# Will this change to a Trainium2 kernel pass its check?

The kernel runs 3 model parts in a row (gemma, jetmoe, whisper) on the 8 cores of one Trainium2 chip. It is written with Tile and Bass and kept as a source tree under src/, which a build step joins into one file. The check builds it, runs it in the instruction-level simulator with the race detector on, and compares the outputs with a reference. The source before the change passes.

## The change

~~~diff
--- a/src/gemma/body.py
+++ b/src/gemma/body.py
@@ -5,7 +5,7 @@
 from src.common.vectors import one_plus
 from src.gemma.attention import attend
 from src.gemma.config import KD, NT
-from src.gemma.down import down, finish, send_x1
+from src.gemma.down import down, finish, make_gain, send_x1
 from src.gemma.loads import (
     load_attention, load_columns, load_down, load_first_group, load_gate_up, load_owned_gain,
 )
@@ -34,7 +34,6 @@
     received = [*k.k_raw, *k.v, *k.mixT, *k.rows.values(), *k.h_main, *k.h_rest]
     k.ex = open_exchange(k, received, 24, 6, "a")
     load_attention(k)
-    load_owned_gain(k)
     load_first_group(k, "w_gate", None)
     k.c.make_ones()
     load_tables(k)
@@ -73,6 +72,7 @@
     play(k, order, STAGES, steps)
     load_gate_up(k, 2, None)
     load_down(k)
+    load_owned_gain(k)
     play(k, "u3 s2* u2* u3 s3 u3 s3* u3*", STAGES, steps)
     k.ex.settle()
     k.free("w0", "mix")
@@ -85,16 +85,17 @@
         between(n)
 def output(k, between):
     k.output_tiles()
+    make_gain(k)
     k.ex_out = open_exchange(k, [k.x1_own, *k.got, *k.next], 2 * NT + 1, 4, "c")
     send_x1(k)
     ends = [finish(k, t) for t in range(NT)]
     for t in range(NT):
-        down(k, t, lambda: run(ends[t - 1], 1) if t else None)
-        if t:
-            run(ends[t - 1])
+        down(k, t, {1: ends[t - 2 : t - 1], 2: ends[t - 1 : t]} if t else {})
         between(t)
-    run(ends[-1], 1)
+    run(ends[NT - 2])
     between(NT)
-    run(ends[-1])
-    k.ex_out.settle()
+    run(ends[NT - 1], 1)
+    between(NT + 1)
+    run(ends[NT - 1])
+    between(NT + 2)
 
--- a/src/gemma/down.py
+++ b/src/gemma/down.py
@@ -1,13 +1,17 @@
 import concourse.bass as bass
 from src.common.exchange import hand_over_blocks
-from src.common.hw import ACT, ALU, AX, DVE, P, ts
+from src.common.hw import ACT, ALU, DVE, P, ts
 from src.common.norms import power
+from src.common.order import run
 from src.common.products import accumulate, combine, product, scaled_sum, take
-from src.gemma.config import CHUNKS, D, EPS, FC, NT, OWN
+from src.common.vectors import one_plus
+from src.gemma.config import CHUNKS, COLS, D, EPS, FC, NT, OWN
 TAKES = (DVE, ACT, DVE, ACT, ACT)
 def send_x1(k):
     k.ex_out.scatter_rows(k.x1_own[:], k.x1[:])
-def down(k, t, meanwhile):
+def make_gain(k):
+    k.g_m2 = one_plus(k, "late", "g_m2", k.g_m2_raw[:], [P, COLS])
+def down(k, t, beside):
     part = k.parts[t % 2]
     if t >= 2:
         k.ex_out.release(part)
@@ -15,19 +19,24 @@
         y = k.psum("y2", [P, hi - lo], turn=len(CHUNKS) * t + c)
         accumulate(k.nc, y[:], [(k.hid[t, n // 3][:, n % 3, :], k.w_down[n][:, lo:hi]) for n in range(FC // P)])
         take(k.nc, TAKES[c], part[:, lo:hi], y[:])
-        if c == 2:
-            meanwhile()
+        for end in beside.get(c, ()):
+            run(end, 1)
     k.ex_out.scatter_blocks(k.got[t][:], part[:])
 def finish(k, t):
-    nc, r = k.nc, k.r[t]
-    nc.vector.tensor_reduce(out=k.y2[:], in_=k.got[t][:].rearrange("p r f -> p f r"), axis=AX, op=ALU.add)
+    nc, r, got, pair = k.nc, k.r[t], k.got[t], k.pair
+    combine(nc, got[:, 0:4, :], got[:, 0:4, :], got[:, 4:8, :], ALU.add)
+    combine(nc, pair[:], got[:, 0:2, :], got[:, 2:4, :], ALU.add)
+    combine(nc, k.y2[:], pair[:, 0, :], pair[:, 1, :], ALU.add)
     nc.vector.tensor_tensor_reduce(
         out=k.rows_out[t][:], in0=k.y2[:], in1=k.y2[:], scale=1.0 / D, scalar=0.0, op0=ALU.mult, op1=ALU.add,
         accum_out=r[:, 8:9],
     )
     combine(nc, k.y2[:], k.y2[:], k.g_m2[:], ALU.mult)
     yield
-    ps, how = (k.psum("sum_y2", [P, 1])[:], {}) if k.spare is None else (k.spare, dict(start=False, skip_group_check=True))
+    if k.spare is None:
+        ps, how = k.psum("sum_y2", [P, 1])[:], {}
+    else:
+        ps, how = k.spare[:, t : t + 1], dict(start=False, skip_group_check=True)
     product(nc, ps, k.same[:].rearrange("p c i -> p (c i)"), r[:, 8:9], **how)
     nc.vector.tensor_scalar_add(r[:, 4:5], ps, EPS)
     power(nc, r[:, 5:6], r[:, 4:5], k.c.minus_half[:])
@@ -36,6 +45,7 @@
 def store(k, t):
     k.stream.store((k.out[ts(t, P), :], k.next[t][:]))
 def keep_own(k, rank):
+    k.nc.gpsimd.memset(k.own[:], 0.0)
     for t in range(NT):
         k.stream.store((k.own[32 * t : 32 * t + OWN, :], k.out[bass.ds(rank * OWN + t * P, OWN), :]))
 
--- a/src/gemma/layer.py
+++ b/src/gemma/layer.py
@@ -22,7 +22,7 @@
         self.wo = tile("wo", "wo", [P, 16, COLS])
         self.xs = tile("mid", "xs", [P, NT, COLS])
         self.g2_raw = tile("w1", "g2_raw", [1, COLS])
-        self.g_m2_raw = tile("w1", "g_m2_raw", [P, COLS])
+        self.g_m2_raw = tile("rows", "g_m2_raw", [P, COLS])
         self.gm_raw = tile("mid", "gm_raw", [P, 2])
         self.gr_raw = tile("mid", "gr_raw", [16, 2])
         self.w_rest = {name: tile("wr", f"{name}_rest", [P, 2, FC]) for name in ("w_gate", "w_up")}
@@ -86,7 +86,7 @@
         self.x1_own = tile("x1_own", "x1_own", [P, NT, COLS])
         self.got = [tile("got", f"got{t}", [P, N_CORES, COLS]) for t in range(NT)]
         self.parts = [tile("parts", f"part{i}", [P, D]) for i in range(2)]
-        self.y2 = tile("sums", "y2", [P, COLS], F32)
+        self.y2, self.pair = tile("sums", "y2", [P, COLS], F32), tile("pair", "pair", [P, 2, COLS], F32)
         self.next = [tile("next", f"next{t}", [P, D]) for t in range(NT)]
         self.rows_out = [tile("rows", f"row_out{t}", [P, COLS]) for t in range(NT)]
         token = tile("rows", "token", [P, OWN], F32)
@@ -99,5 +99,4 @@
     def own_tile(self):
         self.free("w_down", "hid")
         self.own = self.tile("own", "own", [P, D])
-        self.nc.gpsimd.memset(self.own[:], 0.0)
 
--- a/src/gemma/oproj.py
+++ b/src/gemma/oproj.py
@@ -5,7 +5,6 @@
 from src.gemma.config import COLS, EPS, ROOT_D
 def make_gains(k):
     k.g_a2 = one_plus(k, "mid", "g_a2", spread(k, k.g2_raw[:], "gain_a")[:], [P, COLS])
-    k.g_m2 = one_plus(k, "late", "g_m2", k.g_m2_raw[:], [P, COLS])
     k.gm = one_plus(k, "mid", "gm", k.gm_raw[:], [P, 2])
     k.gr = one_plus(k, "mid", "gr", k.gr_raw[:], [16, 2])
 def mine(k, t, n):
--- a/src/gemma/plan.py
+++ b/src/gemma/plan.py
@@ -17,6 +17,7 @@
     x1_own=area("D2", 15872, 2304),
     hid=area("E"),
     sums=area("C", 2 * SLOT, 1152),
+    pair=area("H2", 0, 2304),
     got=area("F"),
     parts=area("G"),
     own=area("D0", 0, 4608),
--- a/src/jetmoe/body.py
+++ b/src/jetmoe/body.py
@@ -31,9 +31,14 @@
 )
 def take_tile(k, b):
     play(k, f"squares:{b} transpose:{b} gather:{b} take:{b}{':1' * (b == TB - 1)}", STAGES)
-def shared_tiles(k):
-    order = f"norms:0:{TB - 1} preload:silu products:0 activate:0 products:1 activate:1 products:2 activate:2"
-    play(k, order, STAGES)
+def early_tiles(k, step):
+    order = (
+        "squares:0 transpose:0 gather:0 take:0",
+        "squares:1 transpose:1 gather:1 take:1 norms:0:2 preload:silu products:0",
+        "activate:0",
+        "squares:2 transpose:2 gather:2 take:2 norms:2:3 products:1 activate:1 products:2 activate:2",
+    )
+    play(k, order[step], STAGES)
 def last_tile(k):
     take_tile(k, TB - 1)
     play(k, f"norms:{TB - 1}:{TB} prepare_scales scales gathered:{ND - 1}:{ND}", STAGES)
--- a/src/jetmoe/dispatch.py
+++ b/src/jetmoe/dispatch.py
@@ -25,8 +25,8 @@
         take_blocks(k.nc, which, k.xT[:, js, ts(b, P)], half_bank(k, h), k.gT[:, js], wide=which == DVE)
 def gathered(k):
     return Sums(k.bank[1:], spans(ND + 2, PER_BANK), CAP, STRIDE)
-def spare_column(k):
-    return gathered(k)[ND + 1][:, 0:1]
+def spare_columns(k):
+    return gathered(k)[ND + 1]
 def gather_tile(k, b):
     sums, x = gathered(k), feature_blocks(k.x[b], ND)
     for j in range(ND):
--- a/src/schedule.py
+++ b/src/schedule.py
@@ -7,7 +7,7 @@
 from src.jetmoe import body as jetmoe_body
 from src.jetmoe.combine import store as store_moe
 from src.jetmoe.config import D as MOE_WIDTH, TB
-from src.jetmoe.dispatch import spare_column
+from src.jetmoe.dispatch import spare_columns
 from src.jetmoe.layer import Jetmoe
 from src.jetmoe.loads import load_gates, load_shared, load_shared_down
 from src.jetmoe.route import route
@@ -29,12 +29,13 @@
         routing = route(moe)
         gemma_body.other_units(gemma, beside_units(moe, routing))
         gemma_body.output(gemma, beside_output(gemma, moe, routing))
-        jetmoe_body.shared_tiles(moe)
         jetmoe_body.last_tile(moe)
-        for t in (NT - 2, NT - 1):
+        for t in (NT - 1, NT - 2):
             store_rows(gemma, t)
+        feed(moe, (3,))
         keep_own(gemma, gemma.program.rank(SP))
-        gemma.free("late", "rows", "sums", "got", "parts", "x1_own")
+        gemma.ex_out.settle()
+        gemma.free("late", "rows", "sums", "pair", "got", "parts", "x1_own")
         jetmoe_body.connect(moe, [P, TEXT_WIDTH])
         jetmoe_body.shared_expert(moe)
         moe.free("ws")
@@ -73,17 +74,14 @@
         elif t == 2:
             store_rows(gemma, 0)
         elif t == NT - 1:
+            store_rows(gemma, 1)
             gemma.own_tile()
-            feed(moe, (3,))
-            store_rows(gemma, 1)
             moe.x = [tile[:, 0:MOE_WIDTH] for tile in gemma.next]
             moe.x_own = gemma.own
             moe.input_tiles()
-            jetmoe_body.take_tile(moe, 0)
-            jetmoe_body.take_tile(moe, 1)
-            gemma.spare = spare_column(moe)
-        else:
-            jetmoe_body.take_tile(moe, 2)
+            gemma.spare = spare_columns(moe)
+        if t >= NT - 1:
+            jetmoe_body.early_tiles(moe, t - NT + 1)
     return between
 def beside_sums(moe, text):
     def between(batch):
~~~

## Review

The diff moves the memset of k.own, adds the tile pair, widens k.spare from one column to several and moves load_owned_gain. The hunks of src/schedule.py hold the order of the calls around output; the move of load_owned_gain is in src/gemma/body.py. Which stages surround output, own_tile, the spare columns and the final frees, and on which calls of between do they fall?

~~~text
$ cat -n src/schedule.py | sed -n '14,92p'
14	from src.whisper import body as whisper_body
15	from src.whisper.config import D as TEXT_WIDTH, T as TEXT_TOKENS
16	from src.whisper.layer import Whisper
17	from src.whisper.loads import next_loads
18	def schedule(program):
19	    with program.tc.manual_schedule():
20	        gemma = Gemma(program, program.outs[0])
21	        gemma_body.prologue(gemma)
22	        gemma_body.attention(gemma)
23	        moe = Jetmoe(program, program.outs[1], program.outs[0][:, 0:MOE_WIDTH])
24	        load_gates(moe)
25	        gemma_body.projection_and_norm(gemma)
26	        gemma_body.first_units(gemma)
27	        load_shared(moe)
28	        feed(moe, range(4, 9))
29	        routing = route(moe)
30	        gemma_body.other_units(gemma, beside_units(moe, routing))
31	        gemma_body.output(gemma, beside_output(gemma, moe, routing))
32	        jetmoe_body.shared_tiles(moe)
33	        jetmoe_body.last_tile(moe)
34	        for t in (NT - 2, NT - 1):
35	            store_rows(gemma, t)
36	        keep_own(gemma, gemma.program.rank(SP))
37	        gemma.free("late", "rows", "sums", "got", "parts", "x1_own")
38	        jetmoe_body.connect(moe, [P, TEXT_WIDTH])
39	        jetmoe_body.shared_expert(moe)
40	        moe.free("ws")
41	        feed(moe, (9, 10), range(9, len(moe.ring.pieces)))
42	        gemma.free("next")
43	        moe.routed_tiles()
44	    jetmoe_body.routed_expert(moe)
45	    text = Whisper(program, program.outs[2], moe.following[0:TEXT_TOKENS, :])
46	    with program.tc.manual_schedule():
47	        jetmoe_body.down_and_sums(moe, beside_sums(moe, text))
48	        gemma.map.close()
49	        moe.map.let_go()
50	        moe.free(*(region for region in moe.map.regions if region not in ("near", "next")))
51	        whisper_body.token_path(text, lambda: store_moe(moe))
52	def feed(moe, slots, pieces=None):
53	    moe.slots(*slots)
54	    moe.ring.feed(f"ring{slots[0]}", pieces or slots)
55	def beside_units(moe, routing):
56	    def between(n):
57	        if n == NT:
58	            moe.program.rank(POOL)
59	        elif n == 2 * NT:
60	            feed(moe, (0,))
61	            load_shared_down(moe)
62	        elif n > 2 * NT:
63	            run(routing, 1)
64	    return between
65	def beside_output(gemma, moe, routing):
66	    def between(t):
67	        if t == 0:
68	            feed(moe, (1, 2))
69	            moe.program.rank(SP)
70	            run(routing, 1)
71	        elif t == 1:
72	            run(routing)
73	        elif t == 2:
74	            store_rows(gemma, 0)
75	        elif t == NT - 1:
76	            gemma.own_tile()
77	            feed(moe, (3,))
78	            store_rows(gemma, 1)
79	            moe.x = [tile[:, 0:MOE_WIDTH] for tile in gemma.next]
80	            moe.x_own = gemma.own
81	            moe.input_tiles()
82	            jetmoe_body.take_tile(moe, 0)
83	            jetmoe_body.take_tile(moe, 1)
84	            gemma.spare = spare_column(moe)
85	        else:
86	            jetmoe_body.take_tile(moe, 2)
87	    return between
88	def beside_sums(moe, text):
89	    def between(batch):
90	        if batch == -1:
91	            whisper_body.first_stages(text)
92	        elif batch == 2:
~~~

The listing answered the order: own_tile and input_tiles come at between(NT - 1), and the frees of late, rows, sums, got and parts after keep_own. Open hazards so far: the columns behind k.spare, used by start=False; the bytes of pair, g_m2_raw and own; ex_out.settle after stores. For the first, which slices of the gathered sums are written, with which start flags, and what clears them?

~~~text
$ cat -n src/jetmoe/dispatch.py | sed -n '1,75p'
1	from src.common.hw import ACT, ALU, BF16, DVE, F32, P, ts
2	from src.common.norms import power, square_sum
3	from src.common.products import accumulate, take, take_blocks, transpose_all
4	from src.common.ring import Sums, spans
5	from src.common.sync import no_wait
6	from src.common.vectors import feature_blocks, split_high_low
7	from src.jetmoe.config import CAP, D, EPS, ND, PER_BANK, STRIDE, TB
8	def sum_squares(k, b):
9	    junk = k.hT[:].rearrange("p j s -> p (j s)")[:, 0:D]
10	    k.squares.append(square_sum(k.nc, k.x[b], k.ssq[:, b : b + 1], junk))
11	def norm_scales(k, first, end):
12	    tiles = slice(first, end)
13	    k.nc.vector.tensor_scalar(
14	        out=k.ssq[:, tiles], in0=k.ssq[:, tiles], scalar1=1.0 / D, scalar2=EPS, op0=ALU.mult, op1=ALU.add
15	    )
16	    power(k.nc, k.rstd[:, tiles], k.ssq[:, tiles], k.c.minus_half[:].to_broadcast([P, end - first]))
17	def half_bank(k, h):
18	    return k.bank[(0, 7)[h]][:].bitcast(BF16).rearrange("p (j t) -> p j t", j=ND // 2)
19	def transpose_tile(k, b):
20	    x = feature_blocks(k.x[b], ND)
21	    transpose_all(k.nc, k.c.ident[:], [(half_bank(k, j // 8)[:, j % 8, :], x[:, j, :]) for j in range(ND)])
22	def evacuate_tile(k, b, *act):
23	    for h in range(2):
24	        js, which = ts(h, ND // 2), ACT if h in act else DVE
25	        take_blocks(k.nc, which, k.xT[:, js, ts(b, P)], half_bank(k, h), k.gT[:, js], wide=which == DVE)
26	def gathered(k):
27	    return Sums(k.bank[1:], spans(ND + 2, PER_BANK), CAP, STRIDE)
28	def spare_column(k):
29	    return gathered(k)[ND + 1][:, 0:1]
30	def gather_tile(k, b):
31	    sums, x = gathered(k), feature_blocks(k.x[b], ND)
32	    for j in range(ND):
33	        k.nc.tensor.matmul(
34	            sums[j], x[:, j, :], k.pick[:, b, :],
35	            start=b == 0 and sums.opens(j), stop=b == TB - 1, skip_group_check=True,
36	        )
37	def slot_scales_prepare(k):
38	    terms = [k.small(name, [P, TB]) for name in ("rs_hi", "rs_lo")]
39	    split_high_low(k.nc, [term[:] for term in terms], k.rstd[:])
40	    k.rs_wide = k.small("rs_wide", [P, 2, TB, P])
41	    for n, term in enumerate(terms):
42	        take(k.nc, DVE, k.rs_wide[:, n], term[:].rearrange("p (b o) -> p b o", o=1).to_broadcast([P, TB, P]))
43	def slot_scales(k):
44	    out = gathered(k)[ND + 1]
45	    accumulate(k.nc, out, [(k.rs_wide[:, n // TB, n % TB, :], k.pick[:, n % TB, :]) for n in range(2 * TB)])
46	    k.slot_rstd = k.small("slot_rstd", [P, CAP], F32)
47	    take(k.nc, DVE, k.slot_rstd[:], out)
48	def evacuate_gathered(k, js, signal=None):
49	    for j in js:
50	        done = k.nc.vector.scalar_tensor_tensor(
51	            k.hT[:, j, :], gathered(k)[j], k.gT[:, j : j + 1], k.slot_rstd[:], ALU.mult, ALU.mult
52	        )
53	        if signal is not None:
54	            done.then_inc(signal, 1)
55	            continue
56	        for square in k.squares:
57	            no_wait(k.tc, done, square, "the slots' scales come from the squares already")
~~~

Those lines answered in part: gather_tile opens a bank only at b == 0 through sums.opens(j), and slot_scales writes the same ND + 1 slice later; the bank-clearing rule is still open. From the plan and layer hunks, the new pair area H2 and the rows region of g_m2_raw come next. Which bytes do H2, rows, late and D0 cover, and which other regions share them?

~~~text
$ cat -n src/gemma/plan.py | sed -n '1,70p'
1	from src.common.arena import SLOT, area
2	REGIONS = dict(
3	    late=area("A", 0, 4416),
4	    rows=area("B"),
5	    mid=area("C"),
6	    x=area("D0"),
7	    xT=area("D1"),
8	    w_in=area("D2"),
9	    mix=area("D3"),
10	    wo=area("E"),
11	    h2=area("F"),
12	    wr=area("G"),
13	    w0=area("H0"),
14	    w1=area("H1"),
15	    w2=area("H2"),
16	    w_down=area("D0 D1 D2", 0, 41472),
17	    x1_own=area("D2", 15872, 2304),
18	    hid=area("E"),
19	    sums=area("C", 2 * SLOT, 1152),
20	    got=area("F"),
21	    parts=area("G"),
22	    own=area("D0", 0, 4608),
23	    next=area("H2", 4736, 18432),
24	)
25	BANKS = dict(
26	    xT=(0, 1, 6), rot=7, k=2, v=3, q=(4, 5), scores=6, pT=1, mix=7,
27	    gain_a=7, row=1, y=(2, 3), sum_y=0, sum_x=6, x1T=0, r2=6,
28	    gate=(4, 2), up=(5, 3),
29	    gate_pipe=(0, 2, 4), up_pipe=(1, 3, 5),
30	    y2=(0, 1, 2, 3, 4, 5), sum_y2=7,
31	)
~~~

The plan, with its hunk, answered: pair takes bytes 0 to 2304 of H2, below next at 4736, w2 covers H2 whole, own starts at D0 byte 0 and w_down covers D0. From area and SLOT in that listing: which regions are placed by area, and does one of them lie in H2 below 4736, in A, B or D0?

~~~text
$ grep -rnE 'area\(|^SLOT|SLOT =|def (free|let_go|close|tile|slots|open|psum|small|settle|release)\(|\.free\(|make_gain|g_m2|memset\(' src
src/jetmoe/body.py:104:    k.free("hs_all")
src/jetmoe/body.py:111:    k.free(*(f"slot{i}" for i in range(k.ring.n)))
src/jetmoe/layer.py:16:    def small(self, name, shape, dtype=BF16):
src/jetmoe/layer.py:18:    def slots(self, *numbers):
src/jetmoe/layer.py:29:        self.free("gates")
src/jetmoe/layer.py:45:        self.free("xT")
src/jetmoe/overflow.py:15:    pool.memset(k.groups[:, N_CORES:N], 1.0)
src/jetmoe/overflow.py:44:    k.free("dense", "dense_w")
src/jetmoe/overflow.py:49:    def tile(name, shape, dtype=BF16, region="dense"):
src/jetmoe/overflow.py:66:    dve.memset(s["eps"], EPS)
src/jetmoe/overflow.py:112:    k.nc.vector.memset(k.x_own[:], 0.0)
src/jetmoe/overflow.py:113:    k.nc.vector.memset(k.weigh[:], 0.0)
src/jetmoe/route.py:21:    pool.memset(k.before[:], 1.0)
src/jetmoe/route.py:24:    pool.memset(k.pick_own[:], 0.0)
src/jetmoe/route.py:62:    nc.vector.memset(run[:, 0, :], 0.0)
src/jetmoe/plan.py:4:    gates=area("A", 4416, 160),
src/jetmoe/plan.py:5:    small=area("H1", 0, 2 * SLOT),
src/jetmoe/plan.py:6:    ws=area("D2", 4608, 11264),
src/jetmoe/plan.py:7:    hT=area("D0", 4768 + SLOT, 5376),
src/jetmoe/plan.py:8:    last=area("C", 2 * SLOT, 1056),
src/jetmoe/plan.py:9:    more=area("H2", 4096, 640),
src/jetmoe/plan.py:10:    xT=area("D1", 0, 16384),
src/jetmoe/plan.py:11:    hsT=area("D1", 16384, 2048),
src/jetmoe/plan.py:12:    s_send=area("D2", 2 * SLOT, 2048),
src/jetmoe/plan.py:13:    hs_all=area("F", 0, 11264),
src/jetmoe/plan.py:14:    next=area("F", 11264, 2560),
src/jetmoe/plan.py:15:    s_recv=area("H2", 0, 4096),
src/jetmoe/plan.py:16:    y_recv=area("A B", 0, 8192),
src/jetmoe/plan.py:17:    near=area("E", 0, 8704),
src/jetmoe/plan.py:18:    sg=area("H2", 4736, 14784),
src/jetmoe/plan.py:19:    hid=area("D1", 0, 7392),
src/jetmoe/plan.py:20:    yw=area("D1", 7392, 8192),
src/jetmoe/plan.py:21:    y_send=area("F G", 13920, 8192),
src/jetmoe/plan.py:22:    slot0=area("H1", 2 * SLOT, SLOT),
src/jetmoe/plan.py:23:    slot1=area("C", 0, SLOT),
src/jetmoe/plan.py:24:    slot2=area("C", SLOT, SLOT),
src/jetmoe/plan.py:25:    slot3=area("D0", 4768, SLOT),
src/jetmoe/plan.py:26:    slot4=area("D3", 0, SLOT),
src/jetmoe/plan.py:27:    slot5=area("D3", SLOT, SLOT),
src/jetmoe/plan.py:28:    slot6=area("H0", 0, SLOT),
(134 lines in all)
~~~

The list showed s_recv in H2 from 0 to 4096, across the bytes of pair at 0 to 2304, hT in D0 from 4768 plus SLOT, and slot3 at D0 4768; own ends at 4608 in the Gemma plan printed before. Following s_recv and slot3 into the layer that the list names: when does moe create s_recv, hT, xT, more and slot3, relative to input_tiles and connect?

~~~text
$ cat -n src/jetmoe/layer.py | sed -n '1,75p'
1	from src.common.hw import BF16, F32, N_BANKS, N_CORES, P
2	from src.common.program import Layer
3	from src.common.ring import Ring
4	from src.common.sync import Signals
5	from src.jetmoe.config import (
6	    BATCHES, CAP, D, DSL, FSJ, FSL, IN_SBUF, ND, NF, N_GROUPS, OWN, PIECE, RING, T, TB, batch_width,
7	)
8	from src.jetmoe.loads import weight_pieces
9	from src.jetmoe.plan import BANKS, REGIONS
10	class Jetmoe(Layer):
11	    def __init__(self, program, out, x_rows):
12	        super().__init__(program, "jetmoe", out, REGIONS, BANKS)
13	        self.x, self.x_rows, self.x_own = None, x_rows, None
14	        self.p = Pipeline(self)
15	        self.ring = Ring(program, RING, weight_pieces(self.ins))
16	    def small(self, name, shape, dtype=BF16):
17	        return self.tile("small", name, shape, dtype)
18	    def slots(self, *numbers):
19	        self.ring.slots |= {i: self.tile(f"slot{i}", f"ring{i}", [P, PIECE]) for i in numbers}
20	    def input_tiles(self):
21	        self.hT = self.tile("hT", "hT", [P, ND, CAP])
22	        self.xT = self.tile("xT", "xT", [P, ND, T])
23	        self.bank = self.map.hold(range(N_BANKS), [P, 512])
24	        self.ssq, self.rstd = self.small("ssq", [P, TB], F32), self.small("rstd", [P, TB], F32)
25	        self.squares = []
26	        self.sg_s = self.small("sg_s", [P, FSL], F32)
27	        self.hs = [self.tile(region, f"hs{b}", [P, FSL]) for b, region in enumerate(("small", "small", "more"))]
28	    def received_tiles(self, following):
29	        self.free("gates")
30	        self.following = self.tile("next", "next_x", following)
31	        tile = self.tile
32	        self.hs_all = tile("hs_all", "hs_all", [P, FSJ, T])
33	        self.s_recv = tile("s_recv", "s_recv", [OWN, D])
34	        self.y_recv = [tile("y_recv", f"y_recv{i}", [P, 2, batch_width(i)]) for i in range(len(BATCHES))]
35	        self.near, self.far = [], []
36	        for i, in_sbuf in enumerate(IN_SBUF):
37	            n, rows = batch_width(i), T - in_sbuf * OWN
38	            self.near.append(tile("near", f"near{i}", [P, in_sbuf // 2, n]))
39	            self.far.append(self.nc.dram_tensor(f"far{i}", [rows, n], BF16) if rows else None)
40	        self.hsT = tile("hsT", "hsT", [P, 2, T])
41	        self.hs_last = tile("last", "hs_last", [P, FSL])
42	        self.sg_last = tile("last", "sg_last", [P, FSL], F32)
43	        self.s_send = tile("s_send", "s_send", [P, TB, DSL])
44	    def routed_tiles(self):
45	        self.free("xT")
46	        self.sg = self.tile("sg", "sg", [P, NF, CAP], F32)
47	        self.hid = self.tile("hid", "hid", [P, NF, CAP])
48	        self.yw = self.tile("yw", "yw", [P, ND, 2, N_CORES, 16])
49	        self.y_send = [self.tile("y_send", f"y_send{i}", [P, 2, batch_width(i)]) for i in range(len(BATCHES))]
50	class Pipeline(Signals):
51	    def __init__(self, k):
52	        names = ("started", "tile3", "blocks", "gated", "upped", "filled", "summed", "taken", "sent", "spent")
53	        super().__init__(k.sems, *names, **dict.fromkeys(("full", "cut", "turned", "rows"), N_GROUPS))
~~~

From the early_tiles hunk of src/jetmoe/body.py: which stages do squares, norms, products and activate name?

~~~text
$ cat -n src/jetmoe/body.py | sed -n '1,80p'
1	from src.common.exchange import open_exchange
2	from src.common.hw import ACT, AF, DVE, N_BANKS, N_CORES, P
3	from src.common.order import play
4	from src.common.ring import Reader
5	from src.common.sync import section
6	from src.jetmoe.combine import collect, finish_sums, hand_on, send_rows, start_sums
7	from src.jetmoe.config import (
8	    BATCHES, BLOCKS_BEFORE, COMPLETE, DOWN, E, ND, N_GROUPS, N_PIECES, SEND_BEHIND, SENDS, TB,
9	)
10	from src.jetmoe.dispatch import (
11	    evacuate_gathered, evacuate_tile, gather_tile, norm_scales, slot_scales, slot_scales_prepare, sum_squares,
12	    transpose_tile,
13	)
14	from src.jetmoe.down import copy_rows, cut_windows, down_pieces, turn_windows
15	from src.jetmoe.overflow import recompute_dense
16	from src.jetmoe.route import load_slots_in_use, load_window_starts
17	from src.jetmoe.routed import (
18	    Projection, activate_gate, gate_projection, multiply_up, up_projection_rest, up_projection_start,
19	)
20	from src.jetmoe.shared import (
21	    shared_activate, shared_gather_send, shared_products, shared_rows_exchange, shared_turn, take_shared_rows,
22	)
23	def preload(k, function):
24	    k.nc.scalar.preload_act_table(dict(silu=AF.Silu)[function])
25	def gathered_blocks(k, first, end):
26	    evacuate_gathered(k, range(first, end))
27	STAGES = dict(
28	    preload=preload, squares=sum_squares, transpose=transpose_tile, gather=gather_tile, take=evacuate_tile,
29	    norms=norm_scales, prepare_scales=slot_scales_prepare, scales=slot_scales, gathered=gathered_blocks,
30	    products=shared_products, activate=shared_activate, turn=shared_turn, load_slots=load_slots_in_use,
31	)
32	def take_tile(k, b):
33	    play(k, f"squares:{b} transpose:{b} gather:{b} take:{b}{':1' * (b == TB - 1)}", STAGES)
34	def shared_tiles(k):
35	    order = f"norms:0:{TB - 1} preload:silu products:0 activate:0 products:1 activate:1 products:2 activate:2"
36	    play(k, order, STAGES)
37	def last_tile(k):
38	    take_tile(k, TB - 1)
39	    play(k, f"norms:{TB - 1}:{TB} prepare_scales scales gathered:{ND - 1}:{ND}", STAGES)
40	def connect(k, following):
41	    k.received_tiles(following)
42	    remote = [k.hs_all, k.s_recv, *k.y_recv, *k.near, k.following]
43	    remote += [far[:, :] for far in k.far if far is not None]
44	    k.ex = open_exchange(k, remote, SENDS, 7, "a", patient=False)
45	def shared_expert(k):
46	    order = f"""
47	        products:3 turn:0 gathered:0:4 turn:1 load_slots gathered:4:8 turn:2 gathered:8:{BLOCKS_BEFORE}
48	    """
49	    play(k, order, STAGES)
50	def gate_section(k, p):
51	    nc = k.nc
52	    with section(k.tc, "gate") as done:
53	        k.shape_reg = nc.tensor.shape_register(0)
54	        nc.tensor.move_shape([k.shape_reg], [[(1, k.n_slots)]])
55	        shared_activate(k, TB - 1, p)
56	        evacuate_gathered(k, range(BLOCKS_BEFORE, ND - 1), signal=p.blocks)
57	        gate_projection(k, p)
58	        activate_gate(k, p)
59	        used = [k.hsT, k.hs_last, k.sg_last, k.rstd, k.c.ident, k.sg, k.hT, k.gT, k.slot_rstd, *k.bank]
60	        done(p.tile3, 4, *used, *k.ring.read())
61	def up_start_section(k, p):
62	    with section(k.tc, "up_start") as done:
63	        p.up = Projection(k, p, 1)
64	        up_projection_start(k, p)
65	        done(p.started, 1, k.hT, *k.bank, *k.ring.read())
66	def up_section(k, p):
67	    with section(k.tc, "up") as done:
68	        up_projection_rest(k, p)
69	        take_shared_rows(k, p)
70	        multiply_up(k, p)
71	        done(p.sent, TB, k.s_send, k.hs_all, k.wsd)
72	        done(p.summed, TB, k.hid, k.c.zeros, *k.bank, *k.ring.read())
73	        done(p.upped, N_BANKS, k.sg, k.hT)
74	def down_section(k, p):
75	    with section(k.tc, "down") as done:
76	        for i, groups in enumerate(BATCHES):
77	            done(p.rows[groups[-1]], 2, k.y_send[i])
78	        done(p.rows[N_GROUPS - 1], 2, k.yw, k.c.ident, k.hid, *k.bank)
79	        for n, i in enumerate(k.ring.last_pieces()):
80	            done(p.spent, n + 1, k.ring.slots[i % k.ring.n])
~~~

The layer lines answered: s_recv arises in received_tiles under connect, after pair is freed, and input_tiles holds the whole set of banks. The diff puts norms and products in early_tiles; products:0 now precedes the last k.spare product, while products:1 and products:2 follow it. Following shared_products and Sums: which banks do they use, and how wide is the ND + 1 slice?

~~~text
$ grep -rnE 'def shared_products|def shared_activate|bank\[|^(ND|CAP|STRIDE|PER_BANK|TB|NT|T|D|OWN|COLS|CHUNKS|RING) =|CAP, |STRIDE|PER_BANK|def opens|def spans|class Sums|def hold|sg_s|k\.hs\[|def accumulate|def product|def store|def one_plus' src
src/jetmoe/dispatch.py:7:from src.jetmoe.config import CAP, D, EPS, ND, PER_BANK, STRIDE, TB
src/jetmoe/dispatch.py:18:    return k.bank[(0, 7)[h]][:].bitcast(BF16).rearrange("p (j t) -> p j t", j=ND // 2)
src/jetmoe/dispatch.py:27:    return Sums(k.bank[1:], spans(ND + 2, PER_BANK), CAP, STRIDE)
src/jetmoe/down.py:5:from src.jetmoe.config import CAP, COMPLETE, DOWN, GROUPS, NF, N_GROUPS, PER_BANK, STRIDE, WIN, in_batch
src/jetmoe/down.py:9:    return Sums(k.bank, DOWN_BANKS, CAP, STRIDE)
src/jetmoe/down.py:23:            need = max(sums.find(blk)[0], fb // PER_BANK) + 1
src/jetmoe/down.py:47:        tb = k.bank[b][:].bitcast(BF16)
src/jetmoe/down.py:56:    src, dst = k.bank[TURN_BANKS[g][u]][:].bitcast(BF16)[:, 0 : n * P], k.y_send[i][:, u, at : at + n * P]
src/jetmoe/config.py:2:T = 512
src/jetmoe/config.py:3:TB = T // P
src/jetmoe/config.py:4:D = 2048
src/jetmoe/config.py:5:ND = D // P
src/jetmoe/config.py:12:OWN = T // N_CORES
src/jetmoe/config.py:15:CAP = 168
src/jetmoe/config.py:17:STRIDE = 170
src/jetmoe/config.py:18:PER_BANK = 3
src/jetmoe/config.py:23:RING = 11
src/jetmoe/layer.py:6:    BATCHES, CAP, D, DSL, FSJ, FSL, IN_SBUF, ND, NF, N_GROUPS, OWN, PIECE, RING, T, TB, batch_width,
src/jetmoe/layer.py:26:        self.sg_s = self.small("sg_s", [P, FSL], F32)
src/jetmoe/overflow.py:8:from src.jetmoe.config import CAP, D, E, EPS, ND, NF, OWN, ROWS, T, TB, WIN
src/jetmoe/overflow.py:71:        tb = k.bank[j % 2][:].bitcast(BF16)[:, 0:P]
src/jetmoe/overflow.py:80:        ps = k.bank[2 * m + 2][:, 0:P]
src/jetmoe/overflow.py:89:    ps = k.bank[6 + c % 2][:, 0:CHUNK]
src/jetmoe/overflow.py:103:        ps = k.bank[c][0:OWN, :]
src/jetmoe/route.py:5:from src.jetmoe.config import CAP, E, ND, OWN, TB, WIN
src/jetmoe/shared.py:3:from src.jetmoe.config import DSL, FSA, FSB, FSJ, FSL, ND, STRIDE, TB
src/jetmoe/shared.py:5:    return k.bank[(0, 7)[b % 2]]
src/jetmoe/shared.py:6:def shared_products(k, b):
src/jetmoe/shared.py:9:def shared_activate(k, b, p=None):
src/jetmoe/shared.py:14:    sg, hs = (k.sg_s, k.hs[b]) if p is None else (k.sg_last, k.hs_last)
src/jetmoe/shared.py:15:    act = nc.scalar.activation(sg[:], bank[:, 0:FSL], AF.Silu, scale=rs)
src/jetmoe/shared.py:20:        hs[:].rearrange("p (j i) -> p j i", j=FSJ), by_block(bank[:, FSL : 2 * FSL]), rs, by_block(sg[:]),
src/jetmoe/shared.py:26:    return k.bank[6][:].bitcast(BF16)[:, 2 * (STRIDE + 2) : 2 * (STRIDE + 2) + 2 * P]
src/jetmoe/shared.py:28:    nc, tb, hs = k.nc, turned_place(k), k.hs[b] if p is None else k.hs_last
src/jetmoe/shared.py:51:    return k.bank[N_BANKS - 1][:, 512 - DSL : 512]
src/jetmoe/routed.py:6:    BLOCKS_BEFORE, BLOCKS_PER_PIECE, CAP, ND, NF, N_PIECES, PER_BANK, STRIDE, TB, UP_START,
src/jetmoe/routed.py:29:    return Sums(k.bank, spans(NF, PER_BANK), CAP, STRIDE)
src/jetmoe/routed.py:32:    cuts = (0, 4 * PER_BANK, 6 * PER_BANK, NF)
src/jetmoe/routed.py:41:    freed_by_act = {(0, PER_BANK * b): lambda b=b: wait(p.gated, b + 1) for b in range(N_BANKS)}
src/jetmoe/combine.py:12:        yield slice(at + n * width, at + (n + 1) * width), k.bank[b][0:OWN, 0:width], which
(61 lines in all)
~~~

Those lines answered: products alternate between banks 0 and 7, PER_BANK 3 over ND 16 plus 2 spans puts slice 17 in bank 6 beside j = 15, and CAP is 168, so columns 2 and 3 fit. From the g_m2_raw hunk in src/gemma/layer.py: what lies in region rows with it, and when are w2 and mid freed against output_tiles?

~~~text
$ cat -n src/gemma/layer.py | sed -n '14,93p'
14	    def weight_tiles(self):
15	        tile = self.tile
16	        self.ga_raw = tile("mid", "ga_raw", [P, KD])
17	        self.rot_raw = tile("w1", "rot_raw", [P, 2, NT, P])
18	        self.x = [tile("x", f"x{t}", [P, D]) for t in range(NT)]
19	        self.wq = tile("w_in", "wq", [P, KD, HD])
20	        self.wk = tile("w_in", "wk", [P, KD, P])
21	        self.wv = tile("w_in", "wv", [P, KD, P])
22	        self.wo = tile("wo", "wo", [P, 16, COLS])
23	        self.xs = tile("mid", "xs", [P, NT, COLS])
24	        self.g2_raw = tile("w1", "g2_raw", [1, COLS])
25	        self.g_m2_raw = tile("w1", "g_m2_raw", [P, COLS])
26	        self.gm_raw = tile("mid", "gm_raw", [P, 2])
27	        self.gr_raw = tile("mid", "gr_raw", [16, 2])
28	        self.w_rest = {name: tile("wr", f"{name}_rest", [P, 2, FC]) for name in ("w_gate", "w_up")}
29	        for name in ("w_gate", "w_up"):
30	            self.keep_columns(name, 0, tile("w0", f"{name}0", [P, 16, 384]))
31	    def keep_columns(self, name, g, w):
32	        self.w_all[name, g], self.w_main[name, g] = w, [w[:, :, P * j : P * j + P] for j in range(3)]
33	    def attention_tiles(self):
34	        tile = self.tile
35	        self.xT = [tile("xT", f"xT{u}", [P, KD, 256]) for u in range(2)]
36	        self.mixT = [tile("mix", f"mixT{t}", [P, N_CORES, 2, P]) for t in range(NT)]
37	        self.h_main = [tile("h2", f"h_main{t}", [P, 16, P]) for t in range(NT)]
38	        self.h_rest = [tile("h2", f"h_rest{t}", [P, 2, P]) for t in range(NT)]
39	        self.cs = tile("w1", "cs", [P, 3, T])
40	        self.rot = tile("w1", "rot", [P, 2, NT, P])
41	        self.k_mine = [tile("w2", f"k_mine{u}", [P, 256]) for u in range(2)]
42	        self.v_mine = [tile("w2", f"v_mine{u}", [P, 2, P]) for u in range(2)]
43	        self.k_raw = [tile("w1", f"k_raw{u}", [P, 2, 256]) for u in range(2)]
44	        self.kT = [tile("w1", f"kT{u}", [P, 2, 256]) for u in range(2)]
45	        self.v = [tile("w1", f"v{u}", [P, 2, 2, P]) for u in range(2)]
46	        self.tmp_k = [tile("w1", f"tmp_k{i}", [P, 2, 256]) for i in range(2)]
47	        self.tmp_q = [tile("w1", f"tmp_q{i}", [P, 2, P]) for i in range(2)]
48	        self.q_raw = [tile("w1", f"q_raw{i}", [P, 2, P]) for i in range(2)]
49	        self.qT = [tile("w2", f"qT{t}", [P, 2, P]) for t in range(NT)]
50	        self.mix = [tile("w2", f"mix{t}", [P, 2, P]) for t in range(NT)]
51	        self.att = [
52	            {
53	                "th": tile("w2", f"th{i}", [P, 384], F32),
54	                "p": tile("w2", f"p{i}", [P, 384]),
55	                "pT": tile("w2", f"pT{i}", [P, 3, P]),
56	                "st": tile("mid", f"st{i}", [P, 8], F32),
57	            }
58	            for i in range(2)
59	        ]
60	        self.yg = [tile("w2", f"yg{t}", [P, COLS], F32) for t in range(NT)]
61	        self.junk = tile("late", "junk", [P, COLS])
62	        self.junk_x = tile("w2", "junk_x", [P, D])
63	        for name in ("sx", "sx_eps", "ra"):
64	            setattr(self, name, tile("mid", name, [P, NT], F32))
65	    def mlp_tiles(self):
66	        tile = self.tile
67	        self.row = {n: tile("mid", f"row_{n}", [P, P], F32) for n in "yx"}
68	        self.rows = {n: tile("mid", f"rows_{n}", [P, P], F32) for n in "yx"}
69	        self.r = [tile("late", f"r{t}", [P, 9], F32) for t in range(NT)]
70	        self.x1 = tile("late", "x1", [P, NT, COLS])
71	        self.x1T = [(tile("mid", f"x1T{t}", [P, 2, P]), tile("mid", f"x1r{t}", [16, 2, P])) for t in range(NT)]
72	        self.r2 = tile("mid", "r2", [P, NT, P], F32)
73	        self.diag = tile("mid", "diag", [P, P], F32)
74	        gate = tile("mid", "gate", [P, 3, P], F32)
75	        self.gu = [
76	            {"gate": gate, "gelu": tile("mid", f"gelu{i}", [P, 3, P]), "up": tile("mid", f"up{i}", [P, 3, P])}
77	            for i in range(2)
78	        ]
79	    def hidden_tiles(self):
80	        self.free("wo", "x", "xT", "w_in")
81	        self.hid = {(t, g): self.tile("hid", f"hid{t}{g}", [P, 3, P]) for t in range(NT) for g in range(NG)}
82	        self.w_down = [self.tile("w_down", f"w_down{n}", [P, D]) for n in range(FC // P)]
83	    def output_tiles(self):
84	        self.free("h2", "w2", "wr", "mid")
85	        tile = self.tile
86	        self.x1_own = tile("x1_own", "x1_own", [P, NT, COLS])
87	        self.got = [tile("got", f"got{t}", [P, N_CORES, COLS]) for t in range(NT)]
88	        self.parts = [tile("parts", f"part{i}", [P, D]) for i in range(2)]
89	        self.y2 = tile("sums", "y2", [P, COLS], F32)
90	        self.next = [tile("next", f"next{t}", [P, D]) for t in range(NT)]
91	        self.rows_out = [tile("rows", f"row_out{t}", [P, COLS]) for t in range(NT)]
92	        token = tile("rows", "token", [P, OWN], F32)
93	        self.nc.vector.tensor_reduce(
~~~

The layer answered: output_tiles frees h2, w2, wr and mid before it creates got, y2, next and token, so pair follows the release of w2, and in the lines printed rows holds four row_out tiles and token beside g_m2_raw. From settle in the diff and area in the plan: where are settle and release, and how large is B?

~~~text
$ grep -rnE 'SLOT\b.*=|AREAS|"B"|\bB=|"A"|def load_owned_gain|g_m2_raw|def settle|def release|wait_ge|sem_clear|\.clear\(|def combine|def one_plus|patient|def scatter_|def store|gpsimd\.(wait|memset|dma|sem)|def accumulate|def product' src/common
src/common/sync.py:34:        on.wait_ge(completed, first + n + 1)
src/common/products.py:3:def accumulate(nc, out, pairs, start=True, stop=True, **how):
src/common/products.py:8:def product(nc, out, lhsT, rhs, **how):
src/common/products.py:39:def combine(nc, dst, a, b, op):
src/common/arena.py:5:SLOT = 8192
src/common/arena.py:6:AREAS = dict(
src/common/arena.py:9:    B=3840,
src/common/arena.py:23:    order, names = list(AREAS), names.split()
src/common/arena.py:26:    whole = sum(AREAS[name] for name in names)
src/common/arena.py:29:    return sum(AREAS[name] for name in order[:first]) + at, size
src/common/arena.py:30:assert sum(AREAS.values()) <= SBUF_BYTES
src/common/arena.py:42:    def release(self, owner):
src/common/stream.py:29:                        sync.wait_ge(*pieces[i - in_flight(i)])
src/common/stream.py:39:    def store(self, *pieces, which=SP):
src/common/stream.py:47:                self.nc.gpsimd.dma_start(out=dst, in_=src).then_inc(sem, 16)
src/common/order.py:30:    def settle(self):
src/common/vectors.py:15:def one_plus(k, region, name, raw, shape):
src/common/ring.py:20:                    sync.wait_ge(self.freed, i - self.n + 1)
src/common/ring.py:27:        engine.wait_ge(self.fed[i % self.n], 16 * (i // self.n + 1))
src/common/exchange.py:5:def open_exchange(k, outs, sends, lanes, stream, patient=True):
src/common/exchange.py:11:    return Exchange(k.tc, block, n - sends - lanes, sends, patient)
src/common/exchange.py:13:    def __init__(self, tc, block, spare, sends, patient):
src/common/exchange.py:14:        self.tc, self.block, self.patient = tc, block, patient
src/common/exchange.py:25:            while self.patient and any(u[0] is lane for u in self.unread):
src/common/exchange.py:49:    def scatter_rows(self, dst, src, **how):
src/common/exchange.py:52:    def scatter_blocks(self, dst, src, **how):
src/common/exchange.py:92:    def release(self, tile):
src/common/exchange.py:95:    def settle(self):
~~~

The list answered the size, B=3840 in src/common/arena.py line 9, and named src/common/exchange.py lines 92 and 95 for release and settle, whose waits those single lines did not show. Following ex_out there: what are lanes, when is a lane reused, and how is a first read of got made to wait?

~~~text
$ cat -n src/common/exchange.py | sed -n '1,80p'
1	from concourse.kernels.custom_comms import collective
2	from src.common.hw import ALL, ALU, N_CORES, POOL
3	from src.common.topology import arms, increments_to_root
4	RING = 34
5	def open_exchange(k, outs, sends, lanes, stream, patient=True):
6	    program = k.program
7	    n = sends + lanes if program.exchanges else RING
8	    assert sends + lanes <= RING
9	    program.exchanges += 1
10	    block = k.tc.collective(replica_groups=ALL, shared_outs=[o[:] for o in outs], sems=n, stream=stream)
11	    return Exchange(k.tc, block, n - sends - lanes, sends, patient)
12	class Exchange:
13	    def __init__(self, tc, block, spare, sends, patient):
14	        self.tc, self.block, self.patient = tc, block, patient
15	        self.cc = block.__enter__()
16	        slots = list(self.cc.sems)[spare:]
17	        self.arrivals, self.lanes = slots[:sends], slots[sends:]
18	        self.unread = []
19	        self.rooted = []
20	    def _begin(self, tracked):
21	        lane = None
22	        if tracked:
23	            lane = self.lanes.pop(0)
24	            self.lanes.append(lane)
25	            while self.patient and any(u[0] is lane for u in self.unread):
26	                self._settle_oldest()
27	        return self.arrivals.pop(0), lane
28	    def _sent(self, lane=None, count=0, srcs=()):
29	        if lane is not None:
30	            self.unread.append((lane, count, list(srcs)))
31	        if self.block is not None:
32	            self.block.__exit__(None, None, None)
33	            self.block = None
34	    def everyone(self, dst, src, repeat=None, tracked=True, later=False, **pattern):
35	        arrived, lane = self._begin(tracked)
36	        if repeat is not None:
37	            pattern["repeat"] = repeat
38	        inc = self.cc.remote_dma_broadcast_einops(dst, src, remote_sem=arrived, local_sem=lane, **pattern)
39	        self._sent(lane, self.tc.nc.gpsimd.remote_dma_broadcast_local_sem_inc, [src])
40	        if later:
41	            return arrived, inc, dst
42	        self.arrive((arrived, inc, dst))
43	    def gather(self, dst, src):
44	        self.everyone(dst, src, _pattern("R p -> S p R", src))
45	    def gather_rows(self, dst, src):
46	        self.everyone(dst, src, _pattern("R p -> S (R p)", src))
47	    def scatter(self, dst, src, **how):
48	        return self.everyone(dst, src, rearrange=_pattern("R (S i) -> S i R", src), **how)
49	    def scatter_rows(self, dst, src, **how):
50	        sizes = dict(i=src.shape[0] // N_CORES)
51	        return self.everyone(dst, src, rearrange=_pattern("R (S i) -> S (R i)", src), sizes=sizes, **how)
52	    def scatter_blocks(self, dst, src, **how):
53	        i, blocks = src.shape[0] // N_CORES, src.rearrange("p (c f) -> p c f", c=N_CORES)
54	        return self.everyone(dst, blocks, rearrange="R (S i) c f -> S (c i) R f", sizes=dict(i=i), **how)
55	    def arrive(self, arrival):
56	        slot, inc, dst = arrival
57	        self.cc.wait_inc(slot, inc, acquire=[dst])
58	    def pair(self, moves):
59	        arrived, lane = self._begin(True)
60	        share = 16 // len(moves(0))
61	        for core in arms(self.tc, [POOL]):
62	            self.cc.remote_dma_fused(
63	                [
64	                    core.transfer(core.rank ^ flip, range(n * share, (n + 1) * share), pieces, arrived)
65	                    for n, (flip, pieces) in enumerate(moves(core.rank % 2))
66	                ],
67	                local_sem=lane,
68	            )
69	        every = [piece for parity in range(2) for _, pieces in moves(parity) for piece in pieces]
70	        self._sent(lane, 16, [src for _, src in every])
71	        self.cc.wait_inc(arrived, 16, acquire=[dst for dst, _ in every])
72	    def to_root(self, slot, src, landing, tracked=True, last=False):
73	        arrived, lane = self._begin(tracked)
74	        self.rooted += [(lane, src)] * tracked
75	        for core in arms(self.tc, [POOL]):
76	            if not core.rank:
77	                self.cc.wait_inc(arrived, increments_to_root(), acquire=landing)
78	                continue
79	            mask = core.engines_to(0)
80	            self.cc.remote_dma(
~~~

Those lines answered: in a patient exchange, _begin settles the oldest sends while the lane it hands out has unread ones; everyone, unless later is set, calls wait_inc with its destination as the acquired buffer; and settle itself stands outside the lines read. The remaining heavy risk is the column of k.spare in bank 6 with start=False. What do the pages on PSUM and matmul say about start, stop and the cleared state of a bank?

~~~text
$ grep -rnE 'pending|zero region|zero_region|start=(True|False)|start flag|accumulat.*(bank|start|stop)|skip_group_check' docs
(library or docs, not printed)
~~~

The pages answered through the lines of docs/trainium-docs/memories/02-psum.md: a start clears written-bits, leaving the other data alone, over the whole bank in the partition quadrants that its matmul writes; a stop changes no bit; and a start=False matmul replaces what stands where the bit is clear. Still open: the steps of finish per run, waits waived with no_wait that the new order could expose, early readers of own, and the load stream of g_m2_raw. What do their lines show?

~~~text
$ grep -rnE 'no_wait\(|g_m2_raw|def load_owned_gain|gather_rows\(|in_flight|def run\(|for _ in range\(|next\(.*None|^    yield|x_own\b|k\.own\b|def rank' src
src/jetmoe/dispatch.py:57:            no_wait(k.tc, done, square, "the slots' scales come from the squares already")
src/jetmoe/layer.py:13:        self.x, self.x_rows, self.x_own = None, x_rows, None
src/jetmoe/overflow.py:112:    k.nc.vector.memset(k.x_own[:], 0.0)
src/jetmoe/route.py:35:    yield
src/jetmoe/route.py:38:    yield
src/jetmoe/route.py:45:    yield
src/jetmoe/route.py:55:    yield
src/jetmoe/routed.py:17:    def run(self, order, before=()):
src/jetmoe/combine.py:14:    return [(k.pick_own[:], k.x_own[:, cols]), (k.c.ident[0:OWN, 0:OWN], k.s_recv[:, cols])]
src/whisper/mlp.py:102:    no_wait(k.tc, own, k.mark["cleared"], "ordered through rstd")
src/whisper/vectors.py:69:        k.own = k.tile("tokens", "own", [80, 2, 7], F32)
src/whisper/vectors.py:70:        return None, lambda: take(nc, DVE, k.own[:], ps[:])
src/whisper/columns.py:11:    nc, own = k.nc, lambda m, n: k.own[:, m, n : n + 1]
src/whisper/columns.py:21:    return res, scaled, k.own[:, :, gain], final
src/whisper/loads.py:52:    k.stream.section("ld_whisper2", k.next_loads, after=after, in_flight=lambda i: IN_FLIGHT)
src/schedule.py:80:            moe.x_own = gemma.own
src/gemma/down.py:29:    yield
src/gemma/down.py:40:        k.stream.store((k.own[32 * t : 32 * t + OWN, :], k.out[bass.ds(rank * OWN + t * P, OWN), :]))
src/gemma/layer.py:25:        self.g_m2_raw = tile("w1", "g_m2_raw", [P, COLS])
src/gemma/attention.py:24:    yield
src/gemma/attention.py:27:    yield
src/gemma/loads.py:30:def load_owned_gain(k):
src/gemma/loads.py:32:        (k.g_m2_raw[ts(c, OWN), :], row(k.ins["g_m2"][ts(c, COLS)]).to_broadcast([OWN, COLS])) for c in range(N_CORES)
src/gemma/loads.py:34:    k.stream.section("ld_g_m2", [Load([k.g_m2_raw], blocks)])
src/gemma/qkv.py:25:    yield
src/gemma/qkv.py:44:    yield
src/gemma/oproj.py:8:    k.g_m2 = one_plus(k, "late", "g_m2", k.g_m2_raw[:], [P, COLS])
src/gemma/oproj.py:23:    yield
src/gemma/oproj.py:45:    k.ex.gather_rows(k.h_rest[t][:], b[:])
src/gemma/oproj.py:49:    yield
src/common/sync.py:27:def no_wait(tc, later, earlier, reason):
src/common/products.py:53:    for _ in range(n):
src/common/stream.py:18:    def section(self, name, loads, after=None, in_flight=lambda i: SLOTS):
src/common/stream.py:28:                    if i >= in_flight(i):
src/common/stream.py:29:                        sync.wait_ge(*pieces[i - in_flight(i)])
src/common/order.py:1:def run(steps, count=None):
src/common/exchange.py:45:    def gather_rows(self, dst, src):
src/common/exchange.py:108:    exchange.gather_rows(x[:, cols], rows)
src/common/program.py:12:    def rank(self, which):
src/common/norms.py:19:    exchange.gather_rows(rows, row)
~~~

The list answered in part: finish holds one yield, at line 29 of src/gemma/down.py, and the gain load is a section of k.stream. src/jetmoe/combine.py reads x_own at line 14, and src/jetmoe/overflow.py clears it at line 112. The body of settle and the tolerance stay unread. Does the changed kernel pass the check?

## Verdict

1. The change delays the g_m2 load, the clearing of own and settle, adds pair, sums got in place, and moves expert tiles around the last two finishes.
2. Memory: pair fills H2 bytes 0 to 2304. output_tiles frees w2 first; s_recv at H2 0 comes in connect, after pair is freed; next starts at 4736, more at 4096. Closed.
3. Region rows gains g_m2_raw in B, 3840 bytes; the four row_out tiles, token and the gain likely fit.
4. Weightiest risk: two start=False products into k.spare. Slice 17 lies in bank 6 with j = 15, whose start at b == 0 clears the written-bits. Both products follow gather:0, use columns 2 and 3, and each first write overwrites. A stop changes no bit. shared_products uses banks 0 and 7. Closed.
5. finish has one yield, so two single runs complete it before store_rows 0 and 1, and next[2] before squares:2. Closed.
6. got is written after everyone acquired it through wait_inc; no later send of output targets it. Rounding the first sums to the type of got is likely within tolerance; open, light.
7. own is cleared before its loads in keep_own. settle still precedes the frees; its body is unread, so a blocked queue stays open, but unlikely.
8. Outcome: likely passes.

Forecast: passes.

## The check

~~~text
tile_stack_gemma_jetmoe_whisper_b.py: 50 modules, 3132 lines
Relative error of output 0 in the simulator: 8.000e-03
Relative error of output 1 in the simulator: 9.048e-03
Relative error of output 2 in the simulator: 1.023e-02
1 passed
~~~

## What the pass rests on

The check answered that the changed kernel passes, with relative errors of 8.000e-03, 9.048e-03 and 1.023e-02. From the verdict, the weightiest choice is the own column for each product into k.spare. In src/gemma/down.py, which lines choose the column, and which quantity reads the result of the second product?

~~~text
$ cat -n src/gemma/down.py | sed -n '14,51p'
14	def down(k, t, beside):
15	    part = k.parts[t % 2]
16	    if t >= 2:
17	        k.ex_out.release(part)
18	    for c, (lo, hi) in enumerate(CHUNKS):
19	        y = k.psum("y2", [P, hi - lo], turn=len(CHUNKS) * t + c)
20	        accumulate(k.nc, y[:], [(k.hid[t, n // 3][:, n % 3, :], k.w_down[n][:, lo:hi]) for n in range(FC // P)])
21	        take(k.nc, TAKES[c], part[:, lo:hi], y[:])
22	        for end in beside.get(c, ()):
23	            run(end, 1)
24	    k.ex_out.scatter_blocks(k.got[t][:], part[:])
25	def finish(k, t):
26	    nc, r, got, pair = k.nc, k.r[t], k.got[t], k.pair
27	    combine(nc, got[:, 0:4, :], got[:, 0:4, :], got[:, 4:8, :], ALU.add)
28	    combine(nc, pair[:], got[:, 0:2, :], got[:, 2:4, :], ALU.add)
29	    combine(nc, k.y2[:], pair[:, 0, :], pair[:, 1, :], ALU.add)
30	    nc.vector.tensor_tensor_reduce(
31	        out=k.rows_out[t][:], in0=k.y2[:], in1=k.y2[:], scale=1.0 / D, scalar=0.0, op0=ALU.mult, op1=ALU.add,
32	        accum_out=r[:, 8:9],
33	    )
34	    combine(nc, k.y2[:], k.y2[:], k.g_m2[:], ALU.mult)
35	    yield
36	    if k.spare is None:
37	        ps, how = k.psum("sum_y2", [P, 1])[:], {}
38	    else:
39	        ps, how = k.spare[:, t : t + 1], dict(start=False, skip_group_check=True)
40	    product(nc, ps, k.same[:].rearrange("p c i -> p (c i)"), r[:, 8:9], **how)
41	    nc.vector.tensor_scalar_add(r[:, 4:5], ps, EPS)
42	    power(nc, r[:, 5:6], r[:, 4:5], k.c.minus_half[:])
43	    scaled_sum(nc, k.rows_out[t][:], k.y2[:], r[:, 5:6], k.x1_own[:, t, :])
44	    hand_over_blocks(k.ex_out, k.next[t][:], k.rows_out[t][:])
45	def store(k, t):
46	    k.stream.store((k.out[ts(t, P), :], k.next[t][:]))
47	def keep_own(k, rank):
48	    k.nc.gpsimd.memset(k.own[:], 0.0)
49	    for t in range(NT):
50	        k.stream.store((k.own[32 * t : 32 * t + OWN, :], k.out[bass.ds(rank * OWN + t * P, OWN), :]))
~~~

From product, which the list placed in src/common/products.py: which start and stop flags reach the matmul when finish passes start=False and skip_group_check=True, and does anything there clear the written-bits of the column first?

~~~text
$ cat -n src/common/products.py | sed -n '1,60p'
1	from src.common.constants import ZEROS
2	from src.common.hw import ACT, AF, ALU, BF16, DVE, P, engine
3	def accumulate(nc, out, pairs, start=True, stop=True, **how):
4	    pairs = list(pairs)
5	    for n, (lhsT, rhs) in enumerate(pairs):
6	        last = nc.tensor.matmul(out, lhsT, rhs, start=start and n == 0, stop=stop and n == len(pairs) - 1, **how)
7	    return last
8	def product(nc, out, lhsT, rhs, **how):
9	    return accumulate(nc, out, [(lhsT, rhs)], **how)
10	def transpose_all(nc, ident, moves):
11	    for dst, src in moves:
12	        last = nc.tensor.transpose(dst, src, ident)
13	    return last
14	def take(nc, which, dst, src):
15	    if which == ACT:
16	        return nc.scalar.copy(out=dst, in_=src)
17	    return engine(nc, which).tensor_copy(dst, src)
18	def take_scaled(nc, which, dst, src, scale):
19	    if which == ACT:
20	        return nc.scalar.mul(dst, src, scale)
21	    return engine(nc, which).tensor_scalar_mul(dst, src, scale)
22	def take_shifted(nc, which, dst, src, bias, scale=None):
23	    if which == ACT:
24	        scale = 1.0 if scale is None else scale
25	        return nc.scalar.activation(out=dst, in_=src, func=AF.Identity, bias=bias, scale=scale)
26	    if scale is None:
27	        return nc.vector.tensor_scalar(out=dst, in0=src, scalar1=bias, scalar2=None, op0=ALU.add)
28	    return nc.vector.tensor_scalar(out=dst, in0=src, scalar1=scale, scalar2=bias, op0=ALU.mult, op1=ALU.add)
29	def take_blocks(nc, which, dst, src, gain, bias=None, wide=False):
30	    if wide:
31	        columns = gain.rearrange("p (j t) -> p j t", t=1).to_broadcast(list(src.shape))
32	        combine(nc, dst, src, columns, ALU.mult)
33	        return
34	    for j in range(src.shape[1]):
35	        if bias is None:
36	            take_scaled(nc, which, dst[:, j, :], src[:, j, :], gain[:, j : j + 1])
37	        else:
38	            take_shifted(nc, which, dst[:, j, :], src[:, j, :], bias[:, j : j + 1], gain[:, j : j + 1])
39	def combine(nc, dst, a, b, op):
40	    return nc.vector.tensor_tensor(out=dst, in0=a, in1=b, op=op)
41	def scaled_sum(nc, dst, a, scale, b, op=ALU.add, **more):
42	    return nc.vector.scalar_tensor_tensor(out=dst, in0=a, scalar=scale, in1=b, op0=ALU.mult, op1=op, **more)
43	def turned(k, use, srcs, turn=0):
44	    rows, cols = srcs[0].shape
45	    ps = k.psum(use, [cols, len(srcs), rows], BF16, turn)
46	    transpose_all(k.nc, k.c.ident[0:rows, 0:rows], [(ps[:, j, :], src) for j, src in enumerate(srcs)])
47	    return ps
48	def turn_into(k, dst, use, srcs, which=DVE, turn=0):
49	    return take(k.nc, which, dst, turned(k, use, srcs, turn)[:])
50	def keep_warm(k, n, bank=None, into=None):
51	    ps = into if into is not None else k.psum(bank, [P, 2 * ZEROS])
52	    out = ps[:, 0 : 2 * ZEROS].rearrange("p (a n) -> p a n", a=2)
53	    for _ in range(n):
54	        k.nc.tensor.matmul(out, k.c.zeros[:, 0:P], k.c.zero_columns(2 * ZEROS), start=True, stop=True)
~~~

The lines answered: line 39 of src/gemma/down.py chooses column t, product passes start=False with stop=True straight to one matmul, and line 41 reads that column as the mean square of the row. Nothing there clears the written-bits. What does the check report when both late finishes share column 0?

Line 39 of src/gemma/down.py gives each late product its own column of slice 17 in bank 6. The written-bits there were cleared by gather:0, so each product, with start=False, overwrites. With one shared column, the product of tile 2 sets the bits and no start clears them before that of tile 3, so tile 3 adds its mean square to that of tile 2. Its scale r[:, 5:6] then comes out near 0.7 of the right one, if the tiles have like mean squares, and output 0 should show wrong values in tile 3.

~~~diff
--- a/src/gemma/down.py
+++ b/src/gemma/down.py
@@ -36,7 +36,7 @@
     if k.spare is None:
         ps, how = k.psum("sum_y2", [P, 1])[:], {}
     else:
-        ps, how = k.spare[:, t : t + 1], dict(start=False, skip_group_check=True)
+        ps, how = k.spare[:, 0:1], dict(start=False, skip_group_check=True)
     product(nc, ps, k.same[:].rearrange("p c i -> p (c i)"), r[:, 8:9], **how)
     nc.vector.tensor_scalar_add(r[:, 4:5], ps, EPS)
     power(nc, r[:, 5:6], r[:, 4:5], k.c.minus_half[:])
~~~

Wrong values are likely: the build and the run should complete without a race report, and the comparison of output 0 should fail, with a relative error likely between 5e-02 and 2e-01, from the last row tile.

~~~text
tile_stack_gemma_jetmoe_whisper_b.py: 50 modules, 3132 lines
Relative error of output 0 in the simulator: 8.470e-02
Relative error of output 1 in the simulator: 8.893e-02
Relative error of output 2 in the simulator: 1.023e-02
E   AssertionError: relative error 8.469927e-02 > 2e-2 in output 0
E   assert 0.08469927043722392 < 0.02
1 failed
~~~

## Why

In src/gemma/down.py, the late products of finish, for tiles 2 and 3, go into k.spare with start=False and skip_group_check=True, each in column t. By docs/trainium-docs/memories/02-psum.md, where earlier matmuls of the kernel have set or cleared the written-bits and the same tensor last wrote the bytes, such a matmul replaces an element with a clear bit, setting it, and adds to one with a set bit. The one-line patch that put both products in column 0 raised the relative error of output 0 from 8.000e-03 to 8.470e-02, above 2e-2. The error does not name the wrong row tile, and no run isolates gather:0, pair or the later settle. In these versions, late products with a column of k.spare to themselves passed; two that shared one gave wrong values.

Read before the verdict: src/schedule.py:14-92, src/jetmoe/dispatch.py:1-75, src/gemma/plan.py:1-70, src/jetmoe/layer.py:1-75, src/jetmoe/body.py:1-80, src/gemma/layer.py:14-93, src/common/exchange.py:1-80.
